# Will this change to a Trainium2 kernel pass its check?

The kernel runs 3 model parts in a row (fastc, vitl, phimoe) on the 8 cores of one Trainium2 chip. It is written with Tile and Bass and kept as a source tree under src/, which a build step joins into one file. The check builds it, runs it in the instruction-level simulator with the race detector on, and compares the outputs with a reference. The source before the change passes.

## The change

~~~diff
--- a/src/phimoe/attend.py
+++ b/src/phimoe/attend.py
@@ -1,5 +1,6 @@
 from src.common.engines import section
 from src.common.names import ACT, ALU, AXIS_X
+from src.common.warm import stay_warm
 from src.phimoe.config import OWN, SCALE
 from src.phimoe.qkv import qkv
 def scores(m, h, qk):
@@ -36,7 +37,7 @@
 def mix(m, h, Pn, v_new):
     nc, pe, act, dve = m.nc, m.pe, m.act, m.dve
     ps = m.arena.bank16(6)
-    pe.wait(Pn)
+    pe.wait(Pn, v_new)
     for t in range(2):
         nc.tensor.transpose(ps[:, t * 64 : t * 64 + 64], h.Pn[:, t * 128 : t * 128 + 128], m.const.ident[0:64, 0:64])
     dve.wait(pe.did(nc.tensor.transpose(ps[0:OWN, 128:192], h.Pn[:, 256:272], m.const.ident[0:64, 0:64])))
@@ -55,9 +56,10 @@
     with section(m, "ph_attend") as done:
         qk, v_new = qkv(m, h)
         mix(m, h, softmax(m, h, *scores(m, h, qk)), v_new)
-        done.pe = [m.const.ident, h.hT, h.wq, h.wk, h.wv, h.rot, h.raw, h.qk, h.keys, h.sT, h.ident32, h.Pn, h.v_new, h.PT, h.PT_new,
+        stay_warm(m, 9, qk)
+        done.pe = [m.const.ident, h.hT, h.wq, h.wk, h.wv, h.rot, h.raw, h.qk, h.keys, h.sT, h.ident32, h.Pn, h.vT, h.v_new, h.PT, h.PT_new, m.const.pick,
                    h.values, *m.arena.pairs]
-        done.act = [h.v_new, h.P, h.s_new, h.stats, m.arena.pairs[0], m.arena.pairs[2]]
+        done.act = [h.vT, h.v_new, h.P, h.s_new, h.stats, m.arena.pairs[0], m.arena.pairs[2]]
         done.dve = [h.c_all, h.xT, h.cols.cols, h.scaled, h.hT, h.raw, h.qk, h.sT, h.s_new, h.mask, h.stats, h.P, h.Pn,
                     h.PT, h.PT_new, h.mix, *m.arena.pairs]
 
--- a/src/phimoe/qkv.py
+++ b/src/phimoe/qkv.py
@@ -7,32 +7,32 @@
     return to_all(h.y1_all[:, :, :], v.y1[:, :], "R p f -> S p R f")
 def qkv(m, h):
     nc, pe, act, dve = m.nc, m.pe, m.act, m.dve
-    half = m.pid_dve & 1
+    half, wide = m.pid_dve & 1, [128, 2, 8, OWN]
     mine = h.c_all[:, 7, :].rearrange("p (k t) -> p k t", t=ROWS)[:, :, m.ds(half * OWN, OWN)]
     dve.wait(dve.did(nc.vector.tensor_copy(out=h.xT[:, :, :], in_=mine)))
-    wide = [128, 2, 8, OWN]
     gain, bias = (h.cols.cols[:, 16 * j : 16 * j + 16].rearrange("p (c k) -> p c k", c=2).unsqueeze(3).to_broadcast(wide) for j in range(2))
-    for c in range(2):
-        t = dve.did(nc.vector.tensor_tensor(h.scaled[:, c, :, :], h.xT[:, :, :], gain[:, c], ALU.mult))
-    dve.wait(t)
-    for c in range(2):
-        t = dve.did(nc.vector.tensor_tensor(h.hT[:, c, :, :], h.scaled[:, c, :, :], bias[:, c], ALU.add))
+    dve.wait(dve.did(nc.vector.tensor_tensor(h.scaled[:, :, :, :], h.xT[:, :, :].unsqueeze(1).to_broadcast(wide), gain, ALU.mult)))
+    t = dve.did(nc.vector.tensor_tensor(h.hT[:, :, :, :], h.scaled[:, :, :, :], bias, ALU.add))
     hT = h.hT[:, :, :, :].rearrange("p c k t -> p (c k) t")
     pe.wait(t)
-    ps = m.arena.bank(0)[:, 0 : 5 * OWN]
-    for j in range(5):
-        w, c = (h.wq, j * 128) if j < 4 else (h.wk, 0)
+    ps, ready = m.arena.bank(0)[:, 0 : 6 * OWN], []
+    for j in range(6):
+        w, c = (h.wq, j * 128) if j < 4 else ((h.wk, h.wv)[j - 4], 0)
+        ps = m.arena.bank(0 if j < 5 else 1)[:, j % 5 * OWN : (j % 5 + 1) * OWN]
         for k in range(16):
-            t = nc.tensor.matmul(ps[:, j * OWN : (j + 1) * OWN], lhsT=w[:, k, c : c + 128], rhs=hT[:, k, :], start=k == 0, stop=k == 15)
-    dve.wait(pe.did(t))
-    raw = dve.did(nc.vector.tensor_copy(out=h.raw[:, :, :].rearrange("p h b -> p (h b)"), in_=ps))
-    pv = m.arena.bank(1)[0:OWN, 0:128]
-    for k in range(16):
-        t = nc.tensor.matmul(pv, lhsT=hT[:, k, :], rhs=h.wv[:, k, :], start=k == 0, stop=k == 15)
-    act.wait(pe.did(t))
-    v_new = act.did(nc.scalar.copy(out=h.v_new[:, :], in_=pv))
-    ps = m.arena.bank(2)[:, 0 : 5 * OWN]
+            t = nc.tensor.matmul(ps, lhsT=w[:, k, c : c + 128], rhs=hT[:, k, :], start=k == 0, stop=k == 15)
+        if j > 3:
+            ready.append(pe.did(t))
+    dve.wait(ready[0])
+    raw = dve.did(nc.vector.tensor_copy(out=h.raw[:, :, :].rearrange("p h b -> p (h b)"), in_=m.arena.bank(0)[:, 0 : 5 * OWN]))
+    act.wait(ready[1])
+    vT = act.did(nc.scalar.copy(out=h.vT[:, :], in_=ps))
+    turned = m.arena.bank(2)[:, 0 : 5 * OWN]
     pe.wait(raw)
-    dve.wait(pe.did(nc.tensor.matmul(ps, lhsT=h.rot[:, :], rhs=h.raw[:, :, :], start=True, stop=True)))
-    return dve.did(nc.vector.tensor_copy(out=h.qk[:, :, :].rearrange("p h b -> p (h b)"), in_=ps)), v_new
+    dve.wait(pe.did(nc.tensor.matmul(turned, lhsT=h.rot[:, :], rhs=h.raw[:, :, :], start=True, stop=True)))
+    qk = dve.did(nc.vector.tensor_copy(out=h.qk[:, :, :].rearrange("p h b -> p (h b)"), in_=turned))
+    pv = m.arena.bank16(6)[0:OWN, 256:384]
+    pe.wait(vT)
+    act.wait(pe.did(nc.tensor.transpose(pv, h.vT[:, :], m.const.ident[:, :])))
+    return qk, act.did(nc.scalar.copy(out=h.v_new[:, :], in_=pv))
 
--- a/src/phimoe/state.py
+++ b/src/phimoe/state.py
@@ -24,6 +24,7 @@
         self.hT = place("ph_hT", [128, 2, 8, OWN], BF16)
         self.raw = place("ph_raw", [128, 5, OWN], BF16)
         self.qk = place("ph_qk", [128, 5, OWN], BF16)
+        self.vT = place("ph_vT", [128, OWN], BF16)
         self.v_new = place("ph_v_new", [OWN, 128], BF16)
         self.sT = place("ph_sT", [128, 2, 64], F32)
         self.s_new = place("ph_s_new", [64, OWN], F32)
~~~

## Review

The change moves the value projection into a transposed tile h.vT, adds a transpose through bank16(6), and adds stay_warm to the attention section. Which waits, banks and tiles does src/phimoe/attend.py use around these places before the change?

~~~text
$ cat -n src/phimoe/attend.py | sed -n '1,70p'
1	from src.common.engines import section
2	from src.common.names import ACT, ALU, AXIS_X
3	from src.phimoe.config import OWN, SCALE
4	from src.phimoe.qkv import qkv
5	def scores(m, h, qk):
6	    nc, pe, dve = m.nc, m.pe, m.dve
7	    q = h.qk[:, 0:4, :]
8	    pe.wait(qk)
9	    ps = m.arena.bank(5)[0:64, 0:OWN]
10	    new = pe.did(nc.tensor.matmul(ps, lhsT=q.rearrange("p h b -> p (h b)"), rhs=h.qk[:, 4, :], start=True, stop=True))
11	    by_key = m.arena.bank(3)[:, 0:128].rearrange("p (t h b) -> p t h b", t=2, b=OWN)
12	    for b in range(OWN):
13	        for t in range(2):
14	            last = nc.tensor.matmul(by_key[:, t, :, b], lhsT=h.keys[:, b, t, :], rhs=q[:, :, b], start=True, stop=True)
15	    dve.wait(new)
16	    s_new = dve.did(nc.vector.tensor_tensor(h.s_new[:, :], ps, h.mask[:, :], ALU.add))
17	    dve.wait(pe.did(last))
18	    pe.wait(dve.did(nc.vector.tensor_copy(out=h.sT[:, :, :], in_=by_key.rearrange("p t h b -> p t (h b)"))))
19	    for t in range(2):
20	        last = nc.tensor.transpose(m.arena.bank(4)[0:64, t * 128 : t * 128 + 128], h.sT[:, t, :], h.ident32[:, :])
21	    return pe.did(last), s_new
22	def softmax(m, h, rows, s_new):
23	    nc, act, dve, st = m.nc, m.act, m.dve, h.stats
24	    past = m.arena.bank(4)[0:64, 0:256]
25	    dve.wait(s_new)
26	    dve.did(nc.vector.tensor_reduce(out=st[:, 1:2], in_=h.s_new[:, :], axis=AXIS_X, op=ALU.max))
27	    dve.wait(rows)
28	    dve.wait(dve.did(nc.vector.tensor_reduce(out=st[:, 0:1], in_=past, axis=AXIS_X, op=ALU.max)))
29	    act.wait(dve.did(nc.vector.tensor_scalar(st[:, 2:3], st[:, 0:1], st[:, 1:2], -SCALE, ALU.max, ALU.mult)))
30	    act.did(nc.scalar.activation(out=h.P[:, 0:256], in_=past, func=ACT.Exp, scale=SCALE, bias=st[:, 2:3], accum_out=st[:, 3:4]))
31	    t = act.did(nc.scalar.activation(out=h.P[:, 256:272], in_=h.s_new[:, :], func=ACT.Exp, scale=SCALE, bias=st[:, 2:3], accum_out=st[:, 4:5]))
32	    dve.wait(t)
33	    dve.wait(dve.did(nc.vector.tensor_tensor(st[:, 5:6], st[:, 3:4], st[:, 4:5], ALU.add)))
34	    dve.wait(dve.did(nc.vector.reciprocal(st[:, 6:7], st[:, 5:6])))
35	    return dve.did(nc.vector.tensor_scalar(h.Pn[:, :], h.P[:, :], st[:, 6:7], None, ALU.mult))
36	def mix(m, h, Pn, v_new):
37	    nc, pe, act, dve = m.nc, m.pe, m.act, m.dve
38	    ps = m.arena.bank16(6)
39	    pe.wait(Pn)
40	    for t in range(2):
41	        nc.tensor.transpose(ps[:, t * 64 : t * 64 + 64], h.Pn[:, t * 128 : t * 128 + 128], m.const.ident[0:64, 0:64])
42	    dve.wait(pe.did(nc.tensor.transpose(ps[0:OWN, 128:192], h.Pn[:, 256:272], m.const.ident[0:64, 0:64])))
43	    dve.did(nc.vector.tensor_copy(out=h.PT_new[:, :], in_=ps[0:OWN, 128:192]))
44	    t = dve.did(nc.vector.tensor_copy(out=h.PT[:, :, :].rearrange("p t c -> p (t c)"), in_=ps[:, 0:128]))
45	    out = m.arena.bank(7)[:, 0:64]
46	    cols, weights = out.rearrange("p (h b) -> p h b", b=OWN), h.PT[:, :, :].rearrange("p t (h b) -> p t h b", b=OWN)
47	    pe.wait(v_new, t)
48	    nc.tensor.matmul(out, lhsT=h.v_new[:, :], rhs=h.PT_new[:, :], start=True, stop=False)
49	    for b in range(OWN):
50	        for t in range(2):
51	            last = nc.tensor.matmul(cols[:, :, b], lhsT=h.values[:, b, t, :], rhs=weights[:, t, :, b], start=False, stop=b == OWN - 1 and t == 1)
52	    dve.wait(pe.did(last))
53	    dve.did(nc.vector.tensor_copy(out=h.mix[:, :], in_=out))
54	def attend(m, h):
55	    with section(m, "ph_attend") as done:
56	        qk, v_new = qkv(m, h)
57	        mix(m, h, softmax(m, h, *scores(m, h, qk)), v_new)
58	        done.pe = [m.const.ident, h.hT, h.wq, h.wk, h.wv, h.rot, h.raw, h.qk, h.keys, h.sT, h.ident32, h.Pn, h.v_new, h.PT, h.PT_new,
59	                   h.values, *m.arena.pairs]
60	        done.act = [h.v_new, h.P, h.s_new, h.stats, m.arena.pairs[0], m.arena.pairs[2]]
61	        done.dve = [h.c_all, h.xT, h.cols.cols, h.scaled, h.hT, h.raw, h.qk, h.sT, h.s_new, h.mask, h.stats, h.P, h.Pn,
62	                    h.PT, h.PT_new, h.mix, *m.arena.pairs]
~~~

The diff imports stay_warm from src.common.warm, and it uses m.arena.bank16 and m.const.pick. Where in src are stay_warm, bank16, pairs and pick defined and used?

~~~text
$ grep -rnE 'stay_warm|bank16|\.pairs|\bpick\b' src
src/vitl/mlp.py:39:        done.pe = [v.mix_got, m.const.ident, m.const.pick, v.b_o, v.mixT, v.wo, *s.xn, m.arena.pairs[0], m.arena.pairs[2], m.arena.pairs[3]]
src/vitl/mlp.py:40:        done.act = [v.mixT, v.hT, v.cols.cols, m.arena.pairs[3]]
src/vitl/mlp.py:41:        done.dve = [v.mixT, v.hT, v.cols.cols, v.x, v.xr, *s.own(), *s.xn, m.arena.pairs[2], m.arena.pairs[3]]
src/vitl/mlp.py:70:        done.pe = [v.up[3], *v.down, v.hT, v.hid, *s.xn, m.const.ident, *m.arena.pairs]
src/vitl/mlp.py:71:        done.act = [v.hid, v.rinv, m.const.half, v.cols.cols, h.cT, m.arena.pairs[0], m.arena.pairs[1], m.arena.pairs[3]]
src/vitl/mlp.py:72:        done.dve = [v.y1, v.xb, h.cT, *s.own(), *s.xn, m.arena.pairs[2], m.arena.pairs[3]]
src/vitl/fold.py:30:        done.act += [v.cols.cols, self.m.arena.pairs[2]]
src/vitl/fold.py:35:        done.pe = [v.raw, v.ba16, v.bv, m.const.pick, m.arena.pairs[1]]
src/vitl/fold.py:36:        done.dve = [v.bias, v.bv2, v.cols.cols, m.arena.pairs[1]]
src/vitl/fold.py:49:    dve.wait(pe.did(nc.tensor.matmul(ps, lhsT=m.const.pick[0:1, 0, 0:1], rhs=v.bv[:, :], start=False, stop=True)))
src/vitl/enter.py:4:from src.common.warm import keep_warm, stay_warm
src/vitl/enter.py:39:        stay_warm(m, 11, dve.now())
src/vitl/enter.py:40:        done.pe = [v.c_all[0], v.folded, m.const.ident, m.const.pick, m.arena.pairs[0], m.arena.pairs[1]]
src/vitl/enter.py:41:        done.act = [v.rinv, m.const.half, v.kT, v.bias, m.arena.pairs[1]]
src/vitl/enter.py:42:        done.dve = [v.qT, v.bias, m.arena.pairs[0]]
src/vitl/enter.py:61:        done.pe = [v.c_all[1], v.c, v.folded, v.bv2, m.const.pick, *m.arena.pairs]
src/vitl/enter.py:62:        done.act = [v.kT, v.V, v.bias, *m.arena.pairs[1:]]
src/vitl/enter.py:63:        done.dve = [v.qT, v.V, v.bias, m.arena.pairs[0], m.arena.pairs[2], m.arena.pairs[3]]
src/vitl/attend.py:5:from src.common.warm import stay_warm
src/vitl/attend.py:29:        stay_warm(m, 8, a.pair_free[0])
src/vitl/attend.py:31:        done.pe = [v.qT, v.kT, v.V, m.const.tops, m.const.minus, m.const.ident, m.const.pick, *v.PT, *m.arena.pairs]
src/vitl/attend.py:32:        done.act = [v.qT, v.rinv, m.const.half, *v.PT, *m.arena.pairs[2:]]
src/vitl/attend.py:33:        done.dve = [m.const.tops, v.rinv, v.mix_send, m.arena.pairs[0], m.arena.pairs[1], m.arena.pairs[3]]
src/common/warm.py:2:    pick = m.const.pick[:, :, :].rearrange("p j c -> p (j c)")
src/common/warm.py:3:    return m.nc.tensor.matmul(out, lhsT=m.const.ident[:, :], rhs=pick[:, 0:512], start=True, stop=True)
src/common/warm.py:4:def stay_warm(m, n, free=None):
src/common/arena.py:9:        self.pairs = [nc.alloc_psum_tensor(f"banks{2 * i}{2 * i + 1}", [128, 2, BANK], F32) for i in range(4)]
src/common/arena.py:17:        return self.pairs[i // 2][:, i % 2, :]
src/common/arena.py:18:    def bank16(self, i):
src/common/consts.py:9:        self.pick = at("pick", [128, 4, WIDE], BF16, offset + 512)
src/common/consts.py:19:        pool.wait(pool.did(g.memset(self.pick[:, :, :], 0.0)))
src/common/consts.py:20:        pool.did(g.affine_select(out=self.pick[:, :, :], in_=self.pick[:, :, :], compare_op=ALU.not_equal, fill=1.0, base=0,
src/common/consts.py:25:        return [self.ident, self.minus, self.pick, self.half, self.tops]
src/common/consts.py:27:    return m.nc.tensor.matmul(out, lhsT=m.const.pick[:, j, 0:n], rhs=rows, start=first, stop=last)
src/common/columns.py:20:        out = m.arena.bank16(bank)[:, 0 : self.n]
src/common/attention.py:19:        ps = self.m.arena.pairs[p][:, :, :].rearrange("p b c -> p (b c)")
src/common/norms.py:53:                to = m.arena.bank16(6 + i)[:, j * self.pitch : (j + 1) * self.pitch]
src/common/norms.py:59:        return self.m.arena.bank16(6 + i)[:, 0 : half * self.pitch].rearrange("p (k t) -> p k t", t=self.pitch)
src/common/norms.py:67:            self.done.at(self.free[i], m.arena.pairs[3], self.home)
src/common/norms.py:83:            self.done.at(ticks[-1], m.arena.pairs[3], self.home)
(79 lines in all)
~~~

The grep gave the places: stay_warm is defined at src/common/warm.py line 4, bank16 at src/common/arena.py line 18, pick at src/common/consts.py line 9. Which bank does stay_warm write, and on what does it wait?

~~~text
$ cat -n src/common/warm.py | sed -n '1,40p'
1	def idle_matmul(m, out):
2	    pick = m.const.pick[:, :, :].rearrange("p j c -> p (j c)")
3	    return m.nc.tensor.matmul(out, lhsT=m.const.ident[:, :], rhs=pick[:, 0:512], start=True, stop=True)
4	def stay_warm(m, n, free=None):
5	    m.pe.wait(free)
6	    keep_warm(m, n - 1)
7	    m.pe.did(idle_matmul(m, m.arena.bank(0)))
8	def keep_warm(m, n, bank=0):
9	    for _ in range(n):
10	        idle_matmul(m, m.arena.bank(bank))
~~~

stay_warm waits on its third argument and writes bank 0, from m.const.ident and m.const.pick, with one counted matmul at line 7. How do section, wait and did in src/common/engines.py count and order the engines?

~~~text
$ cat -n src/common/engines.py | sed -n '1,80p'
1	from contextlib import contextmanager
2	class Line:
3	    def __init__(self, sem, engine):
4	        self.engine, self.sem, self.n, self.seen = engine, sem, 0, {}
5	    def did(self, ins):
6	        ins.then_inc(self.sem, 1)
7	        self.n += 1
8	        return self, self.n
9	    def wait(self, *ticks):
10	        for tick in ticks:
11	            if tick is None:
12	                continue
13	            line, n = tick
14	            if self.seen.get(line, 0) < n:
15	                self.engine.wait_ge(line.sem, n)
16	                self.seen[line] = n
17	    def now(self):
18	        return self, self.n
19	class Done:
20	    def __init__(self):
21	        self.pe, self.act, self.dve, self.pool, self.more = [], [], [], [], {}
22	    def at(self, tick, *tensors):
23	        line, n = tick
24	        self.more.setdefault((line.sem, n), []).extend(tensors)
25	@contextmanager
26	def section(m, name):
27	    lines = {"pe": m.pe, "act": m.act, "dve": m.dve, "pool": m.pool}
28	    for line in lines.values():
29	        line.n, line.seen = 0, {}
30	    done, table = Done(), {}
31	    with m.tc.tile_critical(name=name, done=table):
32	        yield done
33	        for key, line in lines.items():
34	            tensors = getattr(done, key)
35	            assert line.n > 0 or not tensors, (name, key)
36	            if line.n:
37	                table.setdefault((line.sem, line.n), []).extend(whole(t) for t in tensors)
38	        for key, tensors in done.more.items():
39	            table.setdefault(key, []).extend(whole(t) for t in tensors)
40	def whole(t):
41	    return t[(slice(None),) * len(t.shape)]
42	class Banks:
43	    def __init__(self, m, banks):
44	        self.m, self.banks, self.turn, self.free = m, banks, 0, {}
45	    def take(self):
46	        b = self.banks[self.turn % len(self.banks)]
47	        self.turn += 1
48	        self.m.pe.wait(self.free.get(b))
49	        return b
50	    def give(self, b, tick):
51	        self.free[b] = tick
~~~

Line counters restart per section and waits are on counts of one engine. How does src/common/arena.py place the banks and bank16, and do banks 0 and 1 share one pair tensor?

~~~text
$ cat -n src/common/arena.py | sed -n '1,60p'
1	from src.common.names import BF16, F32
2	SLAB_BYTES = 212_000
3	BANK = 512
4	class Arena:
5	    def __init__(self, nc):
6	        self.nc = nc
7	        self.base = (nc.sbuf_base + 31) // 32 * 32
8	        self.slab = nc.alloc_sbuf_tensor("slab", [128, SLAB_BYTES // 4], F32)
9	        self.pairs = [nc.alloc_psum_tensor(f"banks{2 * i}{2 * i + 1}", [128, 2, BANK], F32) for i in range(4)]
10	    def at(self, name, shape, dtype, offset):
11	        size = 4 if dtype == F32 else 2
12	        for n in shape[1:]:
13	            size *= n
14	        assert offset % 32 == 0 and offset + size <= SLAB_BYTES, (name, offset, size)
15	        return self.nc.alloc_sbuf_tensor_at(name, shape, dtype, offset=self.base + offset)
16	    def bank(self, i):
17	        return self.pairs[i // 2][:, i % 2, :]
18	    def bank16(self, i):
19	        return self.bank(i).bitcast(BF16)
~~~

bank16 is a bitcast of one bank, and banks 6 and 7 form pairs[3], which done.act in the change does not list. Hazards named: where h.vT lies, pairs[3] missing from done.act, bank 6 shared. How does src/phimoe/state.py place the neighbours of h.vT?

~~~text
$ cat -n src/phimoe/state.py | sed -n '1,75p'
1	from src.common.columns import Columns
2	from src.common.names import BF16, F32
3	from src.common.norms import Norm
4	from src.common.stream import RING, RING_AT, SLOT
5	from src.phimoe.config import C_ALL, COLS, CT, IDENT32, LAST, MASK, MIX_ALL, MIX_ORD, NORM, OWN, ROWS, SMALL, SMALL_END, Y2, Y2_ALL
6	class Phimoe:
7	    def __init__(self, m, stream):
8	        at, i = m.arena.at, m.ins
9	        self.cols = Columns(m, "ph", [(k, i["phimoe_" + k]) for k in ("g_a", "b_a")], COLS, spare=2)
10	        self.ident32 = at("ident32", [128, 128], F32, IDENT32)
11	        self.mask = at("ph_mask", [64, OWN], F32, MASK)
12	        self.tiles16 = at("ph_tiles16", [OWN, 4, OWN], BF16, MASK + 64)
13	        self.rot = at("ph_rot", [128, 128], BF16, MASK + 192)
14	        fixed = RING_AT + RING * SLOT
15	        self.keys, self.values = (at("ph_" + n, [128, OWN, 2, 128], BF16, fixed + b) for n, b in (("keys", 0), ("values", 8192)))
16	        self.cT = at("ph_cT", [128, 8 * ROWS], BF16, CT)
17	        self.c_all = at("ph_c_all", [128, 8, 8 * ROWS], BF16, C_ALL)
18	        self.y1_all = at("ph_y1_all", [128, 8, 1024], BF16, RING_AT + 2 * SLOT)
19	        self.norm = Norm(m, "ph_n", ROWS, 1, 1024, NORM, first=LAST)
20	        self.next, self.m_at = SMALL, at
21	        place = self.small
22	        self.xT = place("ph_xT", [128, 8, OWN], BF16)
23	        self.scaled = place("ph_scaled", [128, 2, 8, OWN], F32)
24	        self.hT = place("ph_hT", [128, 2, 8, OWN], BF16)
25	        self.raw = place("ph_raw", [128, 5, OWN], BF16)
26	        self.qk = place("ph_qk", [128, 5, OWN], BF16)
27	        self.v_new = place("ph_v_new", [OWN, 128], BF16)
28	        self.sT = place("ph_sT", [128, 2, 64], F32)
29	        self.s_new = place("ph_s_new", [64, OWN], F32)
30	        self.P = place("ph_P", [64, 272], F32)
31	        self.Pn = place("ph_Pn", [64, 272], BF16)
32	        self.PT = place("ph_PT", [128, 2, 64], BF16)
33	        self.PT_new = place("ph_PT_new", [OWN, 64], BF16)
34	        self.stats = place("ph_stats", [64, 8], F32)
35	        self.mix = place("ph_mix", [128, 64], BF16)
36	        assert self.next <= SMALL_END
37	        self.mix_all = at("ph_mix_all", [128, 8, 64], BF16, MIX_ALL)
38	        self.mixT = at("ph_mixT", [128, 16, ROWS], BF16, MIX_ORD)
39	        self.y2 = at("ph_y2", [128, 256], BF16, Y2)
40	        self.y2_all = at("ph_y2_all", [128, 2048], BF16, Y2_ALL)
41	        self.wq = stream.add("ph_wq", 16, 0, i["phimoe_w_q"])
42	        self.wk, self.wv, self.wo = (stream.add("ph_w" + c, 17, b, i["phimoe_w_" + c]) for c, b in (("k", 0), ("v", 4096), ("o", 8192)))
43	    def small(self, name, shape, dtype):
44	        size = 4 if dtype == F32 else 2
45	        for n in shape[1:]:
46	            size *= n
47	        self.next, at = self.next + (size + 31) // 32 * 32, self.next
48	        return self.m_at(name, shape, dtype, at)
49	    def load(self, m, done):
50	        q, i = m.nc.sync, m.ins
51	        for t, k in ((self.keys, "phimoe_k_past"), (self.values, "phimoe_v_past")):
52	            sem = m.tc.alloc_semaphore("in_" + k)
53	            for b in range(0, OWN, 8):
54	                q.dma_start(out=t[:, b : b + 8, :, :], in_=i[k][b : b + 8, 0, :, :].rearrange("b (t p) e -> p b t e", p=128)).then_inc(sem, 16)
55	            done.more[(sem, 32)] = [t]
56	        r = self.cols.n - 2
57	        self.cols.load(m, done, q, [(self.cols.rows[r + j : r + j + 1, c : c + 64], i[k]) for j, k in enumerate(("phimoe_cos", "phimoe_sin")) for c in (0, 64)])
~~~

state.py places the small tiles one after the other from SMALL and asserts only next at or below SMALL_END at line 36; the last small tile is h.mix. What are SMALL, SMALL_END, OWN and the addresses of the tiles around them in src/phimoe/config.py?

~~~text
$ cat -n src/phimoe/config.py | sed -n '1,60p'
1	ROWS, WIDTH = 32, 2048
2	OWN = 16
3	LAST = 96
4	EPS = 1e-6
5	SCALE = 0.088388348
6	COLS, IDENT32, MASK = 210496, 210944, 211456
7	SMALL, SMALL_END, CT, C_ALL = 12288, 18432, 43008, 43520
8	Y2_ALL, NORM, MIX_ALL, MIX_ORD, Y2 = 18432, 22528, 34816, 35840, 36864
~~~

SMALL is 12288 and SMALL_END 18432: the tiles' sizes 256, 1024, 512, 160, 160, 256, 512, 64, 1088, 544, 256, 128, 32 and 128 add up to 5120, so the old end is 17408 and h.vT's 32 bytes move it to 17440. The next hazard: done.act in the change omits pairs[3] although ACT reads bank 6 for h.v_new. Do the pages under docs say what done must list?

~~~text
$ grep -rnE 'done=|done table|`done`' docs
(library or docs, not printed)
~~~

The grep pointed to docs/trainium-docs/programming-models/02-tile.md lines 118 to 160. With done, is a left-out use by ACT allowed when a later PE tick lists the same pairs[3]?

~~~text
$ cat -n docs/trainium-docs/programming-models/02-tile.md | sed -n '116,170p'
(library or docs, not printed)
~~~

Those lines say a listed tile is finished when all its keys are reached, so pairs[3] under PE's last tick counts, and that at a section's edges Tile orders accesses to tensors that alloc_sbuf_tensor_at placed on shared bytes under different names. Which phimoe uses of SMALL_END, h.mix and h.v_new does src hold?

~~~text
$ grep -rnE 'add_row\(|\.small\(|h\.mix\b|v_new|SMALL_END|FREE|^[A-Z0-9_, (]+= *\(?[0-9]*|^    [0-9, _]+\)' src
src/main.py:3:EIGHT, HEADS = ("core_a", "core_b", "hbm"), ("core_a", "core_b")
src/vitl/config.py:1:TOKENS, WIDTH, HIDDEN, HEADS = 1024, 1024, 4096, 16
src/vitl/config.py:2:FIRST = 256
src/vitl/config.py:3:OWN = 128
src/vitl/config.py:4:EPS = 1e-5
src/vitl/config.py:5:SLOPE = 1.702
src/vitl/config.py:6:COLS, SMALL = 208896, 209920
src/vitl/config.py:7:PT, Y1, V, MIX_SEND, MIX_GOT, MIXT, XR, B_O, X1, QT, KT, C_ALL = (
src/vitl/config.py:8:    2048, 10240, 13952, 18432, 20480, 22528, 24576, 25600, 27648, 43008, 47104, 51200)
src/vitl/config.py:9:HID = C = 2048
src/vitl/config.py:10:XB, B_DOWN, NORM, HT = 31744, 35840, 37888, 40096
src/vitl/mlp.py:14:        add_row(m, ps, v.b_o[:, cols], 0, 128)
src/vitl/plan.py:1:ORDER = "MMM r M" + "e m e r e m e" + "e v m e v r e m e" * 5 + "e v e v r e e" + "e v e v e e" + "v v"
src/vitl/enter.py:53:                add_row(m, ps, v.bv2[:, :], 0, 128)
src/common/arena.py:2:SLAB_BYTES = 212_000
src/common/arena.py:3:BANK = 512
src/common/stream.py:3:SLOT = 16384
src/common/stream.py:4:RING = 8
src/common/stream.py:5:RING_AT = 61440
src/common/names.py:2:BF16 = mybir.dt.bfloat16
src/common/names.py:3:F32 = mybir.dt.float32
src/common/names.py:4:ACT = mybir.ActivationFunctionType
src/common/names.py:5:ALU = mybir.AluOpType
src/common/names.py:6:AXIS_X = mybir.AxisListType.X
src/common/names.py:7:EVERYONE = [list(range(8))]
src/common/consts.py:2:WIDE = 168
src/common/consts.py:3:TOPS = 210_976
src/common/consts.py:26:def add_row(m, out, rows, j, n, first=True, last=False):
src/phimoe/config.py:1:ROWS, WIDTH = 32, 2048
src/phimoe/config.py:2:OWN = 16
src/phimoe/config.py:3:LAST = 96
src/phimoe/config.py:4:EPS = 1e-6
src/phimoe/config.py:5:SCALE = 0.088388348
src/phimoe/config.py:6:COLS, IDENT32, MASK = 210496, 210944, 211456
src/phimoe/config.py:7:SMALL, SMALL_END, CT, C_ALL = 12288, 18432, 43008, 43520
src/phimoe/config.py:8:Y2_ALL, NORM, MIX_ALL, MIX_ORD, Y2 = 18432, 22528, 34816, 35840, 36864
src/phimoe/state.py:5:from src.phimoe.config import C_ALL, COLS, CT, IDENT32, LAST, MASK, MIX_ALL, MIX_ORD, NORM, OWN, ROWS, SMALL, SMALL_END, Y2, Y2_ALL
src/phimoe/state.py:27:        self.v_new = place("ph_v_new", [OWN, 128], BF16)
src/phimoe/state.py:36:        assert self.next <= SMALL_END
src/phimoe/leave.py:22:    return to_all(h.mix_all[:, :, :], h.mix[:, :], "R p f -> S p R f")
(73 lines in all)
~~~

The grep gave h.mix in src/phimoe/leave.py line 22. The vector multiply and add now take three free dimensions, 2 by 8 by 16, with zero-stride broadcasts on both inputs of the multiply and on the bias of the add. Does the section in src/phimoe/leave.py use the banks or h.mix in a way that the later PE tick leaves unordered?

~~~text
$ cat -n src/phimoe/leave.py | sed -n '1,60p'
1	from src.common.engines import section
2	from src.common.exchange import to_all
3	from src.common.names import ALU
4	from src.phimoe.config import OWN
5	def leave(m, h):
6	    nc, pe, dve, rows = m.nc, m.pe, m.dve, h.norm.p
7	    with section(m, "ph_leave") as done:
8	        by_half = h.mix_all[:, :, :].rearrange("p (v a) (h b) -> p a v h b", a=2, b=OWN)
9	        for a in range(2):
10	            out = h.mixT[:, :, :].rearrange("p (v h) (a b) -> p a v h b", v=4, a=2)[:, a]
11	            t = dve.did(nc.vector.tensor_copy(out=out, in_=by_half[:, a]))
12	        pe.wait(t)
13	        ps = m.arena.bank(0)[rows, 0:256]
14	        for k in range(16):
15	            t = nc.tensor.matmul(ps, lhsT=h.mixT[:, k, :], rhs=h.wo[:, k, :], start=k == 0, stop=k == 15)
16	        dve.wait(pe.did(t))
17	        xr = h.y1_all[rows, 7, m.ds((m.pid_dve & 3) * 256, 256)]
18	        dve.did(nc.vector.tensor_tensor(h.y2[rows, :], ps, xr, ALU.add))
19	        done.pe = [h.mixT, h.wo, m.arena.pairs[0]]
20	        done.dve = [h.mix_all, h.mixT, h.y1_all, h.y2, m.arena.pairs[0]]
21	def mix_to_all(h):
22	    return to_all(h.mix_all[:, :, :], h.mix[:, :], "R p f -> S p R f")
23	def y2_to_all(h):
24	    return to_all(h.y2_all[h.norm.p, :].rearrange("p (r f) -> p r f", f=256), h.y2[h.norm.p, :], "R p f -> S p R f")
~~~

ph_leave uses bank 0 and lists pairs[0], and its DVE copy at line 11 already has three free dimensions; the limit for three in a vector tensor_tensor stays open. The other hazards named are closed by the lines read. Does the changed kernel pass the check?

## Verdict

1. The change forms V transposed in bank 1, copies it to h.vT, turns it through bank 6, merges two DVE loops and adds stay_warm.
2. Memory: the listed sizes in state.py sum to 5120, so h.vT moves the small end from 12288 + 5120 = 17408 to 17440, below SMALL_END 18432. At a section's edges Tile orders accesses to tensors that alloc_sbuf_tensor_at placed on shared bytes under different names (02-tile.md line 154).
3. Bank 6: ACT reads bf16 columns 256 to 384; mix writes columns 0 to 192 after pe.wait(Pn, v_new). PE waits vT before the transpose and ACT waits its tick.
4. done.act omits pairs[3], but PE's last tick follows its wait on v_new, and a tile is finished when all its keys are reached (line 147).
5. stay_warm overwrites bank 0. DVE's raw copy precedes qk, which PE has waited on in scores; ph_leave lists pairs[0].
6. Counts: each Line counts on its semaphore (engines.py lines 4 to 8). PE waits on ACT's vT, which waits on PE's earlier tick: no cycle.
7. The three-free-dimension multiply and add weigh most: no limit was read, so this stays open, but they are likely accepted; a three-dimensional DVE copy stands in ph_leave line 11. Fastc offsets were not read.

Forecast: passes.

## The check

~~~text
tile_stack_fastc_vitl_phimoe.py: 35 modules, 1528 lines
Relative error of output 0 in the simulator: 3.694e-03
Relative error of output 1 in the simulator: 4.542e-03
Relative error of output 2 in the simulator: 5.460e-03
1 passed
~~~

## What the pass rests on

The changed kernel passed, with relative errors 3.694e-03, 4.542e-03 and 5.460e-03, so the three-free-dimension multiply and add were accepted. Does PE's wait for the ACT copy into h.vT carry the new transpose, once only that wait is taken away?

In src/phimoe/qkv.py pe.wait(vT) orders the PE transpose, which reads h.vT, behind the ACT copy that fills it. PE's other waits in qkv, on the hT add and on raw, are for DVE ticks and do not depend on ACT's copy, which waits for ready[1]. Without the wait PE can read h.vT too early, on bytes 14400 to 14432 of the slab, which vl_V (13952 to 16064) held before.

~~~diff
--- a/src/phimoe/qkv.py
+++ b/src/phimoe/qkv.py
@@ -32,7 +32,6 @@
     dve.wait(pe.did(nc.tensor.matmul(turned, lhsT=h.rot[:, :], rhs=h.raw[:, :, :], start=True, stop=True)))
     qk = dve.did(nc.vector.tensor_copy(out=h.qk[:, :, :].rearrange("p h b -> p (h b)"), in_=turned))
     pv = m.arena.bank16(6)[0:OWN, 256:384]
-    pe.wait(vT)
     act.wait(pe.did(nc.tensor.transpose(pv, h.vT[:, :], m.const.ident[:, :])))
     return qk, act.did(nc.scalar.copy(out=h.v_new[:, :], in_=pv))
 
~~~

This should fail in the simulator at the PE transpose of h.vT: likely a RaceCondition between the ACT write and the PE read.

~~~text
tile_stack_fastc_vitl_phimoe.py: 35 modules, 1527 lines
E   concourse.bass_interp.WorkerRaceCondition: Worker process crashed during simulation: 1 (exit code 1), 2 (exit code 1), 3 (exit code 1), 4 (exit code 1), 5 (exit code 1), 6 (exit code 1), 7 (exit code 1), 8 (exit code 1)
E   Worker 1 raised bass_rust.RaceCondition: Single-core race (core 0)
E   READ(timed_kernel/ph_vT_228) without proper synchronization with prior op WRITE(timed_kernel/ph_vT_228) which is Activation instruction #235, but this READ is only synchronized with Activation instructions through #234.
E   Prior Instruction I-3566 : ACT TensorCopy wait:S[did_pe]>=304 out=[dt.bfloat16@timed_kernel/ph_vT_228_set:[[16, 128], [1, 16]]] in=[dt.float32@banks01_set+512:[[1024, 128], [1, 16]]]  update:S[did_act]++1 layer=timed_kernel
E   Current Instruction I-3571 :  PE Matmult out=[dt.bfloat16@banks67_set+256:[[2048, 16], [1, 128]]] in=[dt.bfloat16@timed_kernel/ident_94_set:[[128, 128], [1, 128]], dt.bfloat16@timed_kernel/ph_vT_228_set:[[16, 128], [1, 16]]] start_tensor_calc=True stop_tensor_calc=True is_transpose=True tile_size=(128, 32) tile_position=(0, 0)  update:S[did_pe]++1 layer=timed_kernel
E   Prior WRITE AP: PhysicalAccessPattern(ap=[[16, 128], [1, 16]], offset=0, dtype=dt.bfloat16, dynamic_ap_info=None, memref='timed_kernel/ph_vT_228', memsetref='timed_kernel/ph_vT_228_set', shape_register=None, bass_ap=None)
E   Current READ AP: PhysicalAccessPattern(ap=[[16, 128], [1, 16]], offset=0, dtype=dt.bfloat16, dynamic_ap_info=None, memref='timed_kernel/ph_vT_228', memsetref='timed_kernel/ph_vT_228_set', shape_register=None, bass_ap=None)
E   Shadow view of prior WRITE:1847
E   Shadow view of current READ:1847
E   Prior Instruction Traceback:
E     File "test_sim_stack_fastc_vitl_phimoe.py", line 1161, in test_tile_stack_fastc_vitl_phimoe
E       _rtest()
E     File "test_sim_stack_fastc_vitl_phimoe.py", line 867, in test_tile_stack_fastc_vitl_phimoe
E       _ret = tile_stack_fastc_vitl_phimoe_kernel(tc, ins, outs)
E     File "src/main.py:12, in tile_stack_fastc_vitl_phimoe_kernel
E       schedule__run(common_machine__Machine(tc, ins, outs))
E     File "src/schedule.py:83, in schedule__run
E       schedule__phimoe(m, v, h)
E     File "src/schedule.py:68, in schedule__phimoe
E       phimoe_attend__attend(m, h)
E     File "src/phimoe/attend.py:57, in phimoe_attend__attend
E       qk, v_new = phimoe_qkv__qkv(m, h)
E     File "src/phimoe/qkv.py:29, in phimoe_qkv__qkv
E       vT = act.did(nc.scalar.copy(out=h.vT[:, :], in_=ps))
E   Current Instruction Traceback:
E     File "test_sim_stack_fastc_vitl_phimoe.py", line 1161, in test_tile_stack_fastc_vitl_phimoe
E       _rtest()
E     File "test_sim_stack_fastc_vitl_phimoe.py", line 867, in test_tile_stack_fastc_vitl_phimoe
E       _ret = tile_stack_fastc_vitl_phimoe_kernel(tc, ins, outs)
E     File "src/main.py:12, in tile_stack_fastc_vitl_phimoe_kernel
E       schedule__run(common_machine__Machine(tc, ins, outs))
E     File "src/schedule.py:83, in schedule__run
E       schedule__phimoe(m, v, h)
E     File "src/schedule.py:68, in schedule__phimoe
E       phimoe_attend__attend(m, h)
E     File "src/phimoe/attend.py:57, in phimoe_attend__attend
E       qk, v_new = phimoe_qkv__qkv(m, h)
E     File "src/phimoe/qkv.py:35, in phimoe_qkv__qkv
E       act.wait(pe.did(nc.tensor.transpose(pv, h.vT[:, :], m.const.ident[:, :])))
E   caused by RuntimeError: in instruction I-3571: OpDebugInfo(OpDebugInfoData { op_name: None, tensorizer_id: None, filename: Some("tile_stack_fastc_vitl_phimoe.py"), lineno: Some(897), bass_funcname: Some("phimoe_qkv__qkv"), kernel_name: Some("test_tile_stack_fastc_vitl_phimoe:timed_kernel"), 
E   (The other workers' errors are in this exception's `raised`, and on stderr.)
1 failed
~~~

## Why

In src/phimoe/qkv.py an ACT copy fills h.vT, and pe.wait(vT) holds the PE transpose that reads it until the did_act count of that copy. The changed kernel, with this wait, passed. With that line alone removed, worker 1 raised RaceCondition: the transpose's READ of ph_vT was synchronized with Activation instructions only through #234, while the copy's WRITE was #235. The runs do not isolate the other parts of the change, such as the wait on v_new in mix, the merged DVE operations, the layout of the small tiles, the done lists or stay_warm.

In these versions, PE's reads of the tiles that ACT copies fill in qkv held with a PE wait covering the copy, and the run without that wait for h.vT raced.

Read before the verdict: src/phimoe/attend.py:1-70, src/common/warm.py:1-40, src/common/engines.py:1-80, src/common/arena.py:1-60, src/phimoe/state.py:1-75, src/phimoe/config.py:1-60, docs/trainium-docs/programming-models/02-tile.md:116-170, src/phimoe/leave.py:1-60.
